# Will this change to a Trainium2 kernel pass its check?

The kernel runs 3 model parts in a row (nomic, lumina, bloom560) on the 8 cores of one Trainium2 chip. It is written with Tile and Bass and kept as a source tree under src/, which a build step joins into one file. The check builds it, runs it in the instruction-level simulator with the race detector on, and compares the outputs with a reference. The source before the change passes.

## The change

~~~diff
--- a/src/lumina/bound.py
+++ b/src/lumina/bound.py
@@ -11,15 +11,18 @@
     return [(core.t["l_gains"][:, i, :], core.ins[f"lumina_g_{n}n"].unsqueeze(0)) for i, n in enumerate("qk")]
 def stretch(core):
     t, v = core.t, core.nc.vector
-    core.stream.need(v, "l_tables", "params")
+    core.stream.need(v, "l_tables")
     flat = t["l_cs"][:, :, :, :].rearrange("p n b c -> p n (b c)")
-    bound.stretch(core, t["l_bound"]["columns"][:, 0:1], t["l_nat"][:, 0:2, :], flat[:, 0, :], flat[:, 1, :])
+    core.l_stretched = bound.stretch(core, t["l_bound"]["columns"][:, 0:1], t["l_nat"][:, 0:2, :], flat[:, 0, :], flat[:, 1, :])
+def lengths(core):
+    t, v = core.t, core.nc.vector
+    core.stream.need(v, "params")
     core.dve.by(v.tensor_mul(t["l_squares"][:, :, :], t["l_gains"][:, :, :], t["l_gains"][:, :, :])).wait(v)
     core.dve.by(v.tensor_reduce(t["l_lengths"][:, :], t["l_squares"][:, :, :], mybir.AxisListType.X, mybir.AluOpType.max)).wait(v)
-    return core.dve.by(v.tensor_scalar_mul(t["l_lengths"][:, :], t["l_lengths"][:, :], float(E)))
-def decide(core, bank, ready):
+    core.dve.by(v.tensor_scalar_mul(t["l_lengths"][:, :], t["l_lengths"][:, :], float(E)))
+def decide(core, bank):
     t = core.t["l_bound"]
-    bound.across(core, t, bank, 1, [ready])
+    bound.across(core, t, bank, 1, [core.l_stretched])
     lengths = core.t["l_lengths"]
     return bound.decide(core, t, t["tops"][:, 0:1], lengths[:, 0:1], lengths[:, 1:2])
 
--- a/src/lumina/ffn.py
+++ b/src/lumina/ffn.py
@@ -53,10 +53,10 @@
         dests.append((core.t["l_hidb"][:, m, :], lambda view: view[:, PAIR:PAIR + NEXT]))
     return units.lhsT("g", m), units.lhsT("u", m), dests
 FIRST = (4, 5, 0, 1)
-def first(core, units, ready, came, next_came):
+def first(core, units, ready, came, joined):
     t = core.t
-    parts = [(marks, [t[name][:, k, :] for k in range(KD)], columns, tiles) for marks, name, columns, tiles in (
-        (ready, "l_h2T_own", BLOCK, range(4)), ((came,), "l_h2T", BLOCK, range(4)), ((next_came,), "l_h2b", NEXT, range(2, 4)))]
+    parts = [(marks, [rhs[:, k, :] for k in range(KD)], rhs.shape[2], tiles) for marks, rhs, tiles in (
+        (ready, t["l_h2T_own"], range(4)), ((came,), t["l_h2T"], range(2)), ((joined,), t["l_H"][:, :, BLOCK:], range(2, 4)))]
     first_tiles(core, core.banks.ring(*TURNED, *OUT), [_tile(core, units, m) for m in FIRST], parts, core.l_silu)
     _spent(core, units, 2)
     _spent(core, units, 0)
--- a/src/lumina/flow.py
+++ b/src/lumina/flow.py
@@ -71,9 +71,8 @@
     b_att.loads(core)
     b_cache.projections(core, [*core.now(), y_came.left])
     l_ffn.start(core)
-    l_ffn.first(core, core.l_units, marks, came, next_came)
+    l_ffn.first(core, core.l_units, marks, came, joined)
     x2_came = l_out.share_x2(core, exchange)
-    joined.wait(pe)
     l_ffn.hidden(core, core.l_units, range(2, EARLY))
     parts_came = l_ffn.early(core, exchange, core.dve.mark())
     core.stream.quiet(parts_came)
--- a/src/lumina/fold.py
+++ b/src/lumina/fold.py
@@ -5,9 +5,9 @@
 from src.lumina.config import KD, KX
 PARTS = ((slice(0, 2), PAIR, 0), (slice(0, 2), SINGLE, 256), (slice(2, 3), slice(0, 192), 384))
 class Fold:
-    FIRST = 5
+    FIRST = 7
     def __init__(self, core):
-        self.core = core
+        self.core, self.done = core, 0
         self.ring = Ring(Slot(core.t["l_fold"][:, i, :, :]) for i in range(2))
     def between(self, m):
         core = self.core
@@ -15,9 +15,14 @@
             core.mod_ready = mod.vectors(core, self.came)
             for eng in (core.nc.scalar, core.nc.vector):
                 core.stream.need(eng, "l_wraw")
-        if 0 < m - self.FIRST <= KX:
-            self._weights(m - self.FIRST - 1)
-    def _weights(self, k):
+        elif m > self.FIRST:
+            self._weights()
+    def rest(self):
+        while self.done < KX:
+            self._weights()
+    def _weights(self):
+        k = self.done
+        self.done += 1
         core, t, v = self.core, self.core.t, self.core.nc.vector
         raw, plus = t["l_wraw"], t["l_plus"]
         tmp = self.ring.next()
--- a/src/lumina/inputs.py
+++ b/src/lumina/inputs.py
@@ -9,7 +9,7 @@
         p.halves(name, ins[f"lumina_g_{low}n"], ins[f"lumina_g_{high}n"])
 def tables(core):
     blocks = [((core.pid + s % 2) & 1) * 4 + xored(core.pid >> 1, s // 2) for s in range(8)]
-    core.stream.group("l_tables", [(core.t["l_cs"][:, n, s, :], core.ins[name][bass.ds(block * 128, 128), :])
+    core.stream.group("l_tables", [(core.t["l_cs"][16 * s:16 * (s + 1), n, :, :], core.ins[name][bass.ds(block * 128, 128), :].rearrange("(q j) c -> q j c", j=8))
                                    for s, block in enumerate(blocks) for n, name in enumerate(("lumina_cos", "lumina_sin"))])
 def modulation(core, firsts):
     view = core.ins["lumina_w_mod"].rearrange("(k p) c -> p k c", p=128)
--- a/src/lumina/prep.py
+++ b/src/lumina/prep.py
@@ -9,16 +9,18 @@
             out = t["l_nat"][:, :, 128 * n + 64 * r:128 * n + 64 * (r + 1)].rearrange("p b (c two) -> p b c two", two=2)
             mark = core.dve.by(v.tensor_copy(out, t["l_cs"][:, n, :, :].unsqueeze(3).to_broadcast([128, T // 128, 32, 2])))
     return mark
-def turn(core, ring, ready):
-    t, pe = core.t, core.nc.tensor
-    ready.wait(pe)
+def turn(core, ring):
+    t, pe, turned = core.t, core.nc.tensor, []
+    core.l_spread.wait(pe)
     for half in range(2):
         bank = ring.next()
         ps = half_words(bank.take(pe))
         moves = [(ps[:, 128 * (4 * n + i):128 * (4 * n + i + 1)], t["l_nat"][:, 4 * half + i, 128 * n:128 * (n + 1)])
                  for n in range(2) for i in range(4)]
-        done = core.pe.by(transposes(core, moves))
-        out = t["l_tabT"][:, :, 512 * half:512 * (half + 1)]
-        bank.give(core.on_act(out, ps.rearrange("p (n c) -> p n c", n=2), "Copy", (done,)))
-    return core.act.mark()
+        turned.append((bank, ps, core.pe.by(transposes(core, moves))))
+    return turned
+def keep(core, turned):
+    tab = core.t["l_tabT"][:, :, :].rearrange("p n (c j) -> p n j c", j=8)
+    for half, (bank, ps, done) in enumerate(turned):
+        bank.give(core.on_act(tab[:, :, 4 * half:4 * (half + 1), :], ps.rearrange("p (n j c) -> p n j c", n=2, j=4), "Copy", (done,)))
 
--- a/src/nomic/flow.py
+++ b/src/nomic/flow.py
@@ -32,6 +32,7 @@
 def bulk(core, came):
     core.stream.quiet(came)
     n_in.late(core)
+    l_in.tables(core)
 def small(core):
     for name in ("g_a", "b_a"):
         core.params.vector(f"n_{name}", core.ins[f"nomic_{name}"])
@@ -92,18 +93,22 @@
     small(core)
     l_in.modulation(core, (0, 4))
     att.guard(fork, [])
+    l_bound.stretch(core)
+    core.l_stretched.wait(v)
+    core.l_spread = l_prep.spread(core)
     arrived = n_att.send(core, exchange, att.run(n_att.UNITS, [valued], on_dve=range(4)))
     core.stream.quiet(arrived[-1])
     l_in.modulation(core, (8,))
-    l_in.projections(core)
     tiles = n_out.begin(core, arrived)
     core.params.turn(core.banks.slot[4])
     core.params.ready.wait(act)
     scond = l_mod.condition(core)
     core.pin_table()
     tiles = n_out.project(core, tiles, arrived)
+    turned = l_prep.turn(core, core.banks.ring(6, 7))
     marks = n_out.normalize(core, tiles)
     came = n_out.send(core, exchange, marks)
+    l_prep.keep(core, turned)
     core.l_units = l_ffn.Units(core)
     x1 = n_out.natural(core)
     fold = l_fold.Fold(core)
@@ -111,31 +116,26 @@
         columns = bank.view[:, UNIT:]
         fold.came = l_mod.share(core, exchange, bank, columns, l_mod.matvec(core, columns, scond))
         core.stream.quiet(came)
-        l_in.tables(core)
+        l_in.projections(core)
         core.stream.quiet(fold.came)
         n_in.down(core, free)
         core.l_units.fetch([("d", 0), ("d", 1), ("g", 1)], core.now())
     def between(m):
         fold.between(m)
-        if m == 8:
-            core.l_bounded = l_bound.stretch(core)
-            core.l_bounded.wait(v)
-            core.l_spread = l_prep.spread(core)
-        if m == 10:
-            l_prep.turn(core, core.banks.ring(0, 1), core.l_spread)
-        if m == 11:
-            core.l_bounded = l_bound.decide(core, core.banks.slot[2], core.l_bounded)
+        if m == 5:
+            l_bound.lengths(core)
+        if m == 6:
+            core.l_bounded = l_bound.decide(core, core.banks.slot[2])
     hid = n_ffn.hidden(core, marks, came, modulate, between)
     b_cache.load_keys(core, [core.pe.mark()])
     fed = core.pe.mark()
     main_came = n_ffn.sibling(core, exchange, hid)
+    fold.rest()
     core.stream.quiet(main_came)
     core.l_units.load(2, [fed])
     core.pin_table()
     x1.wait(pe)
     y_main = n_fin.normalize(core, 0, MAIN, "main", *n_ffn.own(core, "main", main_came))
-    banks = core.banks.ring(0, 1, 2, 3)
-    turned = [b_cache.turn(core, banks, 4, True)]
     xn = l_hand.normalize(core, y_main)
     rest_came = n_ffn.share_rests(core, exchange, n_ffn.rests(core))
     l_fold.biases(core)
@@ -143,8 +143,9 @@
     near = l_hand.share_near(core, exchange, own)
     far = l_hand.share_far(core, exchange, near)
     l_fold.keep_biases(core)
-    for i, two in enumerate((5, 6, 7, 3, 2, 1, 0)):
-        turned.append(b_cache.turn(core, banks, two, i % 3 == 1))
+    banks, turned = core.banks.ring(0, 1, 2, 3), []
+    for i, two in enumerate((4, 5, 6, 7, 3, 2, 1, 0)):
+        turned.append(b_cache.turn(core, banks, two, i % 3 == 2))
         if i < 6:
             l_fold.gate_row(core, i)
         if i == 3:
--- a/src/nomic/out_proj.py
+++ b/src/nomic/out_proj.py
@@ -35,7 +35,7 @@
     moved = scales(core, mo, few, EPS, stats(core, mo, few, halves, done))
     agg = stats(core, big, MAIN, *tiles[1])
     ready = [[scaled(core, mo, few, t[f"n_xhat_{rest}"][0:few, HALF * j:HALF * (j + 1)], halves[j], moved, True) for j in range(2)]]
-    core.warm(core.banks.slot[6], 4)
+    core.warm(core.banks.slot[4], 2)
     moved, halves = scales(core, big, MAIN, EPS, agg), tiles[1][0]
     ready.append([scaled(core, big, MAIN, t[f"n_xhat_{main}"][:, HALF * j:HALF * (j + 1)], halves[j], moved, j) for j in range(2)])
     for n in range(2):
@@ -45,11 +45,12 @@
     ps = [half_words(b.take(pe))[:, 0:KD // 2 * BLOCK].rearrange("p (k c) -> p k c", c=BLOCK) for b in banks]
     for (rows, at, name), marks in zip(ROWS, ready):
         for j in range(2):
-            core.warm(core.banks.slot[6], name == "main" and j == 0)
+            core.warm(core.banks.slot[0], 2 * (name == "main" and j == 0))
             marks[j].wait(pe)
             turned = core.pe.by(transposes(core, [(ps[k % 2][:, k // 2, at:at + rows], t[f"n_xhat_{name}"][0:rows, 128 * k:128 * (k + 1)])
                                                   for k in range(KD // 2 * j, KD // 2 * (j + 1))]))
     turned.wait(v)
+    core.warm(core.banks.slot[0], 3)
     marks = []
     for k in range(KD):
         out, gain, bias = t["n_x1T"][:, 0, k, :], core.params.col("n_g_a", k), core.params.col("n_b_a", k)
~~~

## Review

The diff moves stretch, spread and the table turn far earlier in src/nomic/flow.py and writes l_cs, l_nat, l_bound, l_tabT, l_fold and l_squares at new times. Where in src/ is each of these tiles, and l_H, l_h2b, l_wraw and l_gains, placed and used?

~~~text
$ grep -rnE 'l_cs|l_nat|l_bound\b|l_tabT|l_squares|l_lengths|l_gains|l_fold"|l_H"|l_h2b|l_wraw|l_plus' src
src/nomic/flow.py:7:from src.lumina import bound as l_bound
src/nomic/flow.py:39:    core.params.load([*b_cache.vectors(core), *l_bound.gains(core)])
src/nomic/flow.py:121:            core.l_bounded = l_bound.stretch(core)
src/nomic/flow.py:127:            core.l_bounded = l_bound.decide(core, core.banks.slot[2], core.l_bounded)
src/lumina/flow.py:19:    fork = Fork(core, core.t["l_bound"]["flag"][:, :], [core.l_bounded])
src/lumina/inputs.py:12:    core.stream.group("l_tables", [(core.t["l_cs"][:, n, s, :], core.ins[name][bass.ds(block * 128, 128), :])
src/lumina/inputs.py:20:        core.stream.load("l_wraw", core.t["l_wraw"][:, i, :, :], core.ins[f"lumina_w_{n}"].rearrange("(k p) c -> p k c", p=128))
src/lumina/bound.py:6:    core.t["l_bound"] = bound.place(region, "l_bound")
src/lumina/bound.py:7:    region.take("l_gains", [1, 2, E], BF16)
src/lumina/bound.py:8:    region.take("l_squares", [1, 2, E], F32)
src/lumina/bound.py:9:    region.take("l_lengths", [1, 2], F32)
src/lumina/bound.py:11:    return [(core.t["l_gains"][:, i, :], core.ins[f"lumina_g_{n}n"].unsqueeze(0)) for i, n in enumerate("qk")]
src/lumina/bound.py:15:    flat = t["l_cs"][:, :, :, :].rearrange("p n b c -> p n (b c)")
src/lumina/bound.py:16:    bound.stretch(core, t["l_bound"]["columns"][:, 0:1], t["l_nat"][:, 0:2, :], flat[:, 0, :], flat[:, 1, :])
src/lumina/bound.py:17:    core.dve.by(v.tensor_mul(t["l_squares"][:, :, :], t["l_gains"][:, :, :], t["l_gains"][:, :, :])).wait(v)
src/lumina/bound.py:18:    core.dve.by(v.tensor_reduce(t["l_lengths"][:, :], t["l_squares"][:, :, :], mybir.AxisListType.X, mybir.AluOpType.max)).wait(v)
src/lumina/bound.py:19:    return core.dve.by(v.tensor_scalar_mul(t["l_lengths"][:, :], t["l_lengths"][:, :], float(E)))
src/lumina/bound.py:21:    t = core.t["l_bound"]
src/lumina/bound.py:23:    lengths = core.t["l_lengths"]
src/lumina/plan.py:16:    Region(core, P, P_FOLDED, (N_PREP, N_FFN)).take("l_wraw", [128, 3, KD, 64 * HEADS], BF16)
src/lumina/plan.py:19:    low.take("l_cs", [128, 2, T // 128, 32], BF16)
src/lumina/plan.py:21:    e.take("l_nat", [128, T // 128, 256], BF16, (N_PREP, N_FFN))
src/lumina/plan.py:24:    e.take("l_tabT", [128, 2, T], BF16)
src/lumina/plan.py:26:    Region(core, P_WORK, S, (N_FFN, N_FFN)).take("l_fold", [128, 2, 3, 64 * HEADS], F32)
src/lumina/plan.py:38:    e.take("l_h2b", [128, KD, NEXT], BF16)
src/lumina/plan.py:43:    e.take("l_h2b_own", [128, KD, NEXT], BF16)
src/lumina/plan.py:52:    s.take("l_plus", [128, 2, KD], F32)
src/lumina/plan.py:72:    b.take("l_H", [128, KD, PAIR + NEXT], BF16)
src/lumina/mod.py:25:        core.dve.by(v.tensor_scalar_add(t["l_plus"][:, i, :], flat[:, KD * j:KD * (j + 1)], 1.0))
src/lumina/fold.py:11:        self.ring = Ring(Slot(core.t["l_fold"][:, i, :, :]) for i in range(2))
src/lumina/fold.py:17:                core.stream.need(eng, "l_wraw")
src/lumina/fold.py:22:        raw, plus = t["l_wraw"], t["l_plus"]
src/lumina/fold.py:34:    raw, mod0 = t["l_wraw"], t["l_modb"]
src/lumina/fold.py:35:    core.stream.need(pe, "l_wraw")
src/lumina/ffn.py:59:        (ready, "l_h2T_own", BLOCK, range(4)), ((came,), "l_h2T", BLOCK, range(4)), ((next_came,), "l_h2b", NEXT, range(2, 4)))]
src/lumina/ffn.py:68:        mark = tile(core, gate, up, [t["l_H"][:, k, 0:width] for k in range(KD)], width, core.l_silu, dests, between)
src/lumina/out_proj.py:56:            out, gain, bias = t["l_h2T_own"][:, k, :], t["l_plus"][:, 1, k:k + 1], flat[:, 3 * KD + k:3 * KD + k + 1]
src/lumina/out_proj.py:72:    narrow = core.dve.by(v.tensor_copy(t["l_h2b_own"][:, :, :], t["l_h2T_own"][:, :, 0:NEXT]))
src/lumina/out_proj.py:73:    return came, exchange.post("l_h2b", _from_first(t["l_h2b"][:, :, :], t["l_h2b_own"][:, :, :]), [narrow])
src/lumina/out_proj.py:86:    core.dve.by(v.tensor_copy(t["l_H"][:, :, 0:BLOCK], t["l_h2T_own"][:, :, :]))
(47 lines in all)
~~~

The grep placed these tiles in src/lumina/plan.py: l_cs at line 19, l_nat at 21 with span (N_PREP, N_FFN), l_tabT at 24, l_wraw at 16, l_fold at 26, l_H at 72. The tables now load before the nomic attention, and stretch runs before its att.run. Which regions and phases hold these tiles, and which other tiles share their bytes?

~~~text
$ cat -n src/lumina/plan.py | sed -n '1,80p'
1	from src.common.arena import Region
2	from src.common.core import BF16, F32
3	from src.common.layout import END, F1, F2, FFN_STATE, KEYS, P, P_FOLDED, P_MOD, P_TABLES, P_WORK, S, W, WO
4	from src.common.norms import Moments
5	from src.common.stages import L_ATT, L_FFN, L_FIN, L_OUT, L_QKV, N_ATT, N_FFN, N_FIN, N_OUT, N_PREP, N_QKV
6	from src.lumina import bound
7	from src.lumina.config import BLOCK, D, EARLY, FT, HEADS, KD, KX, MODS, NEXT, PAIR, T
8	def place(core, low):
9	    w = Region(core, W, W + 9 * 6144, None)
10	    for i, first in enumerate((N_FFN, N_FFN, N_FIN, N_FIN, N_FIN, N_FIN, N_FFN, L_QKV, L_QKV)):
11	        w.take(f"l_kept{i}" if i < 2 else f"l_unit{i - 2}", [128, 3072], BF16, (first, L_FFN))
12	    w = Region(core, FFN_STATE + 18432, F2, (L_FFN, L_FFN))
13	    for i in range(7, 10):
14	        w.take(f"l_unit{i}", [128, 3072], BF16)
15	    Region(core, WO, F2, (L_QKV, L_OUT)).take("l_wo", [128, KD, D], BF16)
16	    Region(core, P, P_FOLDED, (N_PREP, N_FFN)).take("l_wraw", [128, 3, KD, 64 * HEADS], BF16)
17	    Region(core, P_FOLDED, P_MOD, (N_FFN, L_QKV)).take("l_wf", [128, KX, 3 * 64 * HEADS], BF16)
18	    Region(core, P_MOD, P_TABLES, (N_PREP, N_OUT)).take("l_wmod", [128, KD, MODS * 128], BF16)
19	    low.take("l_cs", [128, 2, T // 128, 32], BF16)
20	    e = Region(core, P_TABLES, S, (N_PREP, N_ATT))
21	    e.take("l_nat", [128, T // 128, 256], BF16, (N_PREP, N_FFN))
22	    Region(core, P_TABLES, S, (N_FIN, L_ATT)).take("l_m2", [128, D], BF16)
23	    e.life = (N_QKV, L_QKV)
24	    e.take("l_tabT", [128, 2, T], BF16)
25	    low.take("l_m5", [128, D], BF16)
26	    Region(core, P_WORK, S, (N_FFN, N_FFN)).take("l_fold", [128, 2, 3, 64 * HEADS], F32)
27	    Region(core, P_WORK, S, (N_FIN, N_FIN)).take("l_xn", [128, D // 2], BF16)
28	    Region(core, P_MOD, P_WORK, (N_FIN, L_QKV)).take("l_xnT", [128, 8, KX, BLOCK], BF16)
29	    core.t["l_rope_at"] = Region(core, P_WORK, P_TABLES, (L_QKV, L_QKV))
30	    at = W + 9 * 6144, F1 + 6144, P_WORK, P_WORK + 3072, P_WORK + 9216
31	    *core.t["l_probs_at"], core.t["l_sums_at"] = [Region(core, a, a + 2048, (L_ATT, L_ATT)) for a in at]
32	    o = Region(core, P_WORK, P_WORK + 10400, (L_OUT, L_OUT))
33	    o.take("l_xn2", [128, D], BF16)
34	    o.at += 3072
35	    Region(core, o.at, S, (L_FIN, L_FIN)).take("l_gated_y", [128, 512], F32)
36	    o.take("l_h2T_own", [128, KD, BLOCK], BF16, (L_OUT, L_FFN))
37	    e = Region(core, P + 16384, P_WORK, (L_OUT, L_FIN))
38	    e.take("l_h2b", [128, KD, NEXT], BF16)
39	    e.take("l_x2b", [128, 8, NEXT], F32)
40	    e.take("l_bparts", [128, 1024], BF16)
41	    e.take("b_oparts", [128, 1024], BF16)
42	    e.take("l_x2b_own", [128, 8, NEXT], F32)
43	    e.take("l_h2b_own", [128, KD, NEXT], BF16)
44	    e.life = (L_FFN, L_FIN)
45	    e.take("l_hidb", [128, EARLY, NEXT], BF16)
46	    e.take("l_silu", [128, 2, PAIR + NEXT], BF16)
47	    core.t["spare"] = e
48	    s = Region(core, S, END, (N_PREP, L_FIN))
49	    s.take("l_scond", [128, KD], BF16)
50	    s.take("l_modc", [128, MODS], F32)
51	    s.take("l_modT", [128, 8, MODS], F32)
52	    s.take("l_plus", [128, 2, KD], F32)
53	    s.take("l_modb", [128, 8 * MODS], BF16)
54	    s.take("l_bias", [128, 2, 3], F32)
55	    s.take("l_vbias", [1, 64 * HEADS], BF16)
56	    s.take("l_ones", [1, 128], BF16)
57	    core.t["l_mo"] = [Moments(s, f"l_mo{i}", 4) for i in range(2)]
58	    core.t["small"] = s
59	    bound.place(core, s)
60	    a = Region(core, F2, P, (L_QKV, L_ATT))
61	    a.take("l_KT", [128, HEADS, T], BF16)
62	    a.take("l_QT", [128, HEADS, T], BF16)
63	    a.take("l_V", [128, T // 128, HEADS, 128], BF16)
64	    a.life = (L_ATT, L_OUT)
65	    a.take("l_mixA", [128, T], BF16)
66	    a.take("l_mixB", [64, T], BF16)
67	    Region(core, F1 + 3072, WO, (L_QKV, L_OUT)).take("l_mixT", [128, KD, BLOCK], BF16)
68	    b = Region(core, F2, P, (L_OUT, L_FIN))
69	    b.take("l_x2", [128, D], F32)
70	    b.life = (L_OUT, L_FFN)
71	    b.take("l_h2T", [128, KD, BLOCK], BF16)
72	    b.take("l_H", [128, KD, PAIR + NEXT], BF16)
73	    g = Region(core, FFN_STATE, FFN_STATE + 18432, (L_FFN, L_FIN))
74	    g.take("l_rs", [128, D], BF16)
75	    g.take("l_y", [128, D], BF16)
76	    g.take("l_hidT", [128, FT, PAIR], BF16)
77	    g.take("l_part", [128, D], BF16)
~~~

src/lumina/plan.py gives l_nat and l_tabT bytes of the region from P_TABLES to S, l_fold the bytes from P_WORK, and l_cs the bytes of the low region passed in as an argument. Line 3 imports these names from src/common/layout.py. What offsets do P, P_FOLDED, P_MOD, P_WORK, P_TABLES and S have there?

~~~text
$ cat -n src/common/layout.py | sed -n '1,50p'
1	LOW, W, A, F1, WO, F2, P, S, END = 16512, 26624, 70400, 101248, 109568, 146432, 169728, 226304, 229368
2	P_FOLDED = P + 13824
3	P_MOD = P_FOLDED + 6912
4	P_WORK = P_MOD + 12288
5	P_TABLES = P_MOD + 27648
6	FFN_STATE = WO
7	KEYS = F1 - 16384
~~~

The place function in src/lumina/plan.py line 8 takes a low region that holds l_cs, while the diff now loads l_cs in bulk and reads it before n_att.send in src/nomic/flow.py. Which nomic tiles does the corresponding plan of the nomic side place, at which offsets and in which stages?

~~~text
$ cat -n src/nomic/plan.py | sed -n '1,75p'
1	from src.common.arena import Region
2	from src.common.core import BF16, F32
3	from src.common.layout import A, F1, F2, P, P_FOLDED, P_MOD, W, WO
4	from src.common.norms import Moments
5	from src.common.stages import L_OUT, N_ATT, N_FFN, N_FIN, N_OUT, N_PREP, N_QKV
6	from src.nomic.config import BLOCK, D, FT, HEADS, KD, OWN, REST, T, UNIT
7	def place(core):
8	    w = Region(core, W, A, (N_PREP, N_FFN))
9	    w.take("n_wqkv", [128, 3, KD, 64 * HEADS], BF16, (N_PREP, N_QKV))
10	    w.take("n_wo", [128, KD, D], BF16, (N_PREP, N_OUT))
11	    w.take("n_wg", [128, KD, FT * 128], BF16)
12	    Region(core, P_FOLDED, P_MOD, (N_PREP, N_QKV)).take("n_wB", [128, KD, 128], BF16)
13	    s = Region(core, w.at, A, (N_QKV, N_ATT))
14	    core.t["n_att_at"] = s
15	    u = Region(core, WO, F2, (N_ATT, N_FFN))
16	    u.take("n_wu", [128, KD, FT * 128], BF16)
17	    u.take("n_wd", [128, FT, D], BF16)
18	    a = Region(core, A, F1, (N_PREP, N_FIN))
19	    a.take("n_rows", [128, 4, D], BF16)
20	    a.take("n_x_main", [128, D], BF16, (N_PREP, N_OUT))
21	    a.take("n_x_rest", [REST, D], BF16, (N_PREP, N_OUT))
22	    core.t["n_mo"] = [Moments(a, f"n_mo{i}", 2) for i in range(2)]
23	    a.take("n_mixT", [128, KD, BLOCK], BF16, (N_ATT, N_OUT))
24	    a.take("n_mixA", [128, OWN], BF16, (N_ATT, N_OUT))
25	    a.take("n_mixB", [64, OWN], BF16, (N_ATT, N_OUT))
26	    a.take("n_x1_main", [128, D], BF16, (N_OUT, N_FIN))
27	    a.take("n_x1T", [128, 2, KD, BLOCK], BF16, (N_OUT, N_FFN))
28	    a.take("n_rs_main", [128, D], BF16, (N_FFN, N_FIN))
29	    for at, name, shape, dtype, first in ((A + 6144, "n_rs_rest", [REST, D], BF16, N_FFN), (A + 7680, "n_mid_rest0", [REST, D // 2], F32, N_FIN),
30	                                          (A + 9472, "n_x1_rest", [REST, D], BF16, N_FFN), (A + 11008, "n_mid_rest1", [REST, D // 2], F32, N_FIN),
31	                                          (F1 + 6144, "n_rest_high", [REST, D // 2], F32, N_FIN)):
32	        Region(core, at, at + 1536, (first, N_FIN)).take(name, shape, dtype)
33	    e = Region(core, F1, F2 + 1024, (N_PREP, N_QKV))
34	    e.take("n_xT", [128, 2, KD, OWN], BF16)
35	    e.take("n_tabT", [128, 2, T], BF16)
36	    core.t["n_rope_at"] = Region(core, e.at, e.at + 4608, (N_QKV, N_QKV))
37	    core.t["n_squares_at"] = [Region(core, e.at + at, e.at + at + 640, (N_QKV, N_QKV)) for at in (4608, 6144)]
38	    e.take("n_x_nat", [128, 10, D + 256], BF16, (N_PREP, N_PREP))
39	    e.at += 1024 + 2560
40	    e.take("n_cs", [128, 2, 10, 32], BF16, (N_PREP, N_PREP))
41	    k = Region(core, F2 + 1024, P, (N_PREP, N_ATT))
42	    k.take("n_KT", [128, HEADS, T], BF16)
43	    k.take("n_QT", [128, HEADS, OWN], BF16)
44	    k.take("n_V", [128, T // 128, HEADS, 128], BF16)
45	    k.take("n_stretch", [128, 2, 320], BF16, (N_PREP, N_QKV))
46	    core.t["n_sums_at"] = Region(core, k.at, P, (N_QKV, N_ATT))
47	    f = Region(core, F1, WO, (N_FIN, L_OUT))
48	    f.take("n_y_main", [128, D], BF16)
49	    f.take("n_y_rest", [REST, D], BF16)
50	    f.life = (N_OUT, N_OUT)
51	    f.take("n_xhat_main", [128, D], BF16)
52	    f.take("n_xhat_rest", [REST, D], BF16)
53	    h = Region(core, F2, P, (N_FFN, N_FFN))
54	    h.take("n_silu", [128, 2, UNIT], BF16)
55	    h.take("n_hidT", [128, FT, UNIT], BF16, (N_FFN, N_FIN))
56	    h.take("n_part_main", [128, D], BF16, (N_FFN, N_FIN))
57	    h.take("n_part_rest", [2 * REST, D], BF16, (N_FFN, N_FIN))
58	    h.life = (N_FIN, N_FIN)
59	    h.take("n_mid_main", [128, D], F32)
~~~

layout.py puts S 8192 bytes above P_TABLES, and src/nomic/plan.py puts n_wqkv, n_wo and n_wg in W to A; the sizes that need HEADS and KD are still unread. In the diff, decide now takes core.banks.slot[2] at m == 6. Which banks does n_ffn.hidden use, and when does it call modulate and between?

~~~text
$ cat -n src/nomic/ffn.py | sed -n '1,70p'
1	from src.common.glu import copy_out, first_tiles, tile
2	from src.common.mm import accumulate
3	from src.common.sems import Ring, Slot
4	from src.nomic.config import BLOCK, D, FT, KD, MAIN, REST, UNIT
5	HALF = D // 2
6	FIRST = 4
7	RESTS_AT = 7
8	OWN, SIB, RESTS = slice(0, MAIN), slice(MAIN, 2 * MAIN), slice(2 * MAIN, UNIT)
9	def _tile(core, m):
10	    t, dests = core.t, []
11	    for first, n, at in ((0, MAIN, 0), (MAIN, REST, 2 * MAIN)):
12	        cols = t["n_hidT"][:, m, at:at + 2 * n].rearrange("p (i j) -> p i j", j=n)
13	        dests.append((cols, lambda view, a=first, n=n: view.rearrange("p (i j) -> p i j", j=BLOCK)[:, :, a:a + n]))
14	    cols = slice(128 * m, 128 * (m + 1))
15	    return [*([t[name][:, k, cols] for k in range(KD)] for name in ("n_wg", "n_wu")), dests]
16	def hidden(core, ready, came, waiting, between):
17	    t, pe = core.t, core.nc.tensor
18	    core.stream.need(pe, "n_wg", "n_wu")
19	    core.glu_banks = core.banks.ring(4, 5, 6, 7)
20	    silu = Ring(Slot(t["n_silu"][:, i, :]) for i in range(2))
21	    parts = [(marks, [t["n_x1T"][:, s, k, :] for k in range(KD)], BLOCK, range(FIRST)) for s, marks in enumerate((ready, (came,)))]
22	    mark = first_tiles(core, core.banks.ring(4, 5, 6, 7, 0, 1, 2, 3), [_tile(core, m) for m in range(FIRST)], parts, silu, lambda: waiting(core.banks.slot[3]))
23	    rhs = [t["n_x1T"][:, :, k, :] for k in range(KD)]
24	    for m in range(FIRST, FT):
25	        mark = tile(core, *_tile(core, m)[:2], rhs, UNIT, silu, _tile(core, m)[2])
26	        between(m)
27	    return mark
28	def _down(core, which, rows, first, close, halves=range(2)):
29	    t, pe, out = core.t, core.nc.tensor, []
30	    for j in halves:
31	        cols = slice(HALF * j, HALF * (j + 1))
32	        ps = core.banks.slot[first + j].take(pe)[0:rows, 0:HALF]
33	        accumulate(core, ps, [(t["n_hidT"][:, k, which], t["n_wd"][:, k, cols]) for k in range(FT)], stop=close)
34	        out.append((ps, core.pe.by(core.last_matmul)))
35	    return out
36	def sibling(core, exchange, ready):
37	    t, marks = core.t, []
38	    core.stream.need(core.nc.tensor, "n_wd")
39	    ready.wait(core.nc.tensor)
40	    for j, (ps, done) in enumerate(_down(core, SIB, MAIN, 0, True)):
41	        marks.append(copy_out(core, j, t["n_part_main"][:, HALF * j:HALF * (j + 1)], ps, done))
42	        core.banks.slot[j].give(marks[-1])
43	    return exchange.post("n_rs_main", lambda r: [(r ^ 1, t["n_rs_main"][:, :], t["n_part_main"][:, :])], marks)
44	def rests(core):
45	    t, pe, ps = core.t, core.nc.tensor, core.banks.slot[RESTS_AT].take(core.nc.tensor)
46	    halves = [ps[64 * j:64 * j + 2 * REST, 0:HALF] for j in range(2)]
47	    for k in range(FT):
48	        for j, half in enumerate(halves):
49	            inst = pe.matmul(half, lhsT=t["n_hidT"][:, k, RESTS], rhs=t["n_wd"][:, k, HALF * j:HALF * (j + 1)], start=k == 0, stop=k == FT - 1)
50	    done = core.pe.by(inst)
51	    core.n_rests = [half[0:REST, :] for half in halves]
52	    return [core.on_act(t["n_part_rest"][REST:2 * REST, HALF * j:HALF * (j + 1)], half[REST:2 * REST, :], "Copy", (done,)) for j, half in enumerate(halves)]
53	def share_rests(core, exchange, marks):
54	    t = core.t
55	    return exchange.post("n_rs_rest", lambda r: [(r ^ 1, t["n_rs_rest"][:, :], t["n_part_rest"][REST:2 * REST, :])], marks)
56	def own(core, name, came):
57	    t, pe, rows = core.t, core.nc.tensor, MAIN if name == "main" else REST
58	    halves = [ps for ps, _ in _down(core, OWN, MAIN, 2, False)] if name == "main" else core.n_rests
59	    came.wait(pe)
60	    for j, ps in enumerate(halves):
61	        cols, ident = slice(HALF * j, HALF * (j + 1)), core.c["ident"][0:rows, 0:rows]
62	        pairs = [(ident, t[f"n_x1_{name}"][0:rows, cols]), (ident, t[f"n_rs_{name}"][0:rows, cols])]
63	        accumulate(core, ps, pairs, start=False, skip_group_check=name == "rest")
64	    return halves, core.pe.by(core.last_matmul)
65	def own_rest(core, came):
66	    (low, high), done = own(core, "rest", came)
67	    moved = core.on_act(core.t["n_rest_high"][:, :], high, "Copy", (done,))
68	    done.wait(core.nc.vector)
69	    return [low, core.t["n_rest_high"][:, :]], moved
~~~

For tiles 2 and 3 the diff merges the came and next_came parts of l_ffn.first into one part on l_H under the joined mark, keeps the came part on l_h2T for tiles 0 and 1, and drops joined.wait(pe) in src/lumina/flow.py. In src/lumina/ffn.py, how does first hand its parts to first_tiles, and what do hidden and the Units class wait for?

~~~text
$ cat -n src/lumina/ffn.py | sed -n '1,78p'
1	from concourse import bass
2	from src.common.exchange import parts_to_all
3	from src.common.glu import copy_out, first_tiles, tile, two_halves
4	from src.common.mm import accumulate
5	from src.common.sems import Ring, Slot
6	from src.common.topology import NEAR
7	from src.lumina.config import BLOCK, EARLY, FT, KD, NEXT, PAIR
8	from src.lumina.out_proj import OUT, TURNED
9	class Units:
10	    def __init__(self, core):
11	        t = core.t
12	        self.core, self.view, self.slot = core, {}, {}
13	        ring = [Slot(t[f"l_unit{i}"]) for i in range(10)]
14	        first = [("g", 2), ("u", 2), ("g", 0), ("u", 0), ("g", 1), ("u", 1)]
15	        self.order = first + [(n, j) for j in range(3, FT // 2) for n in "gu"] + [("d", j) for j in range(2, FT // 2)]
16	        self.place = {unit: ring[i % 10] for i, unit in enumerate(self.order)} | {("d", i): Slot(t[f"l_kept{i}"]) for i in range(2)}
17	    def load(self, count, after=()):
18	        units = self.order[:count]
19	        self.fetch(units, after)
20	    def fetch(self, units, after=()):
21	        first = ((self.core.pid >> 1) & 3) * 2
22	        for name, j in units:
23	            slot = self.place[name, j]
24	            at = ((first + j) & 7) * 256
25	            if name == "d":
26	                view = slot.view[:, :].rearrange("p (k c) -> p k c", k=2)
27	                src = self.core.ins["lumina_w_down"][bass.ds(at, 256), :].rearrange("(k p) c -> p k c", p=128)
28	            else:
29	                view = slot.view[:, :].rearrange("p (k c) -> p k c", k=KD)
30	                src = self.core.ins["lumina_w_gate" if name == "g" else "lumina_w_up"].rearrange("(k p) c -> p k c", p=128)[:, :, bass.ds(at, 256)]
31	            self.core.stream.load(f"l_{name}{j}", view, src, [*slot.owed, *after])
32	            self.view[name, j], self.slot[name, j] = view, slot
33	            if (name, j) in self.order:
34	                self.order.remove((name, j))
35	    def lhsT(self, name, m):
36	        if m % 2 == 0:
37	            self.core.stream.need(self.core.nc.tensor, f"l_{name}{m // 2}")
38	        return [self.view[name, m // 2][:, k, 128 * (m % 2):128 * (m % 2 + 1)] for k in range(KD)]
39	def start(core):
40	    t = core.t
41	    core.glu_banks = core.banks.ring(4, 5, 6, 7)
42	    core.l_silu = Ring(Slot(t["l_silu"][:, i, :]) for i in range(2))
43	    core.l_gated_y = Slot(t["l_gated_y"])
44	    core.l_down, core.side = core.banks.ring(0, 1, 4, 5), core.banks.ring(2, 3)
45	def _spent(core, units, j, load=True):
46	    for name in "gu":
47	        units.slot[name, j].give(core.pe.mark())
48	    if load:
49	        units.load(2)
50	def _tile(core, units, m):
51	    dests = [(core.t["l_hidT"][:, m, :], lambda view: view[:, 0:PAIR])]
52	    if m < EARLY:
53	        dests.append((core.t["l_hidb"][:, m, :], lambda view: view[:, PAIR:PAIR + NEXT]))
54	    return units.lhsT("g", m), units.lhsT("u", m), dests
55	FIRST = (4, 5, 0, 1)
56	def first(core, units, ready, came, next_came):
57	    t = core.t
58	    parts = [(marks, [t[name][:, k, :] for k in range(KD)], columns, tiles) for marks, name, columns, tiles in (
59	        (ready, "l_h2T_own", BLOCK, range(4)), ((came,), "l_h2T", BLOCK, range(4)), ((next_came,), "l_h2b", NEXT, range(2, 4)))]
60	    first_tiles(core, core.banks.ring(*TURNED, *OUT), [_tile(core, units, m) for m in FIRST], parts, core.l_silu)
61	    _spent(core, units, 2)
62	    _spent(core, units, 0)
63	def hidden(core, units, tiles, between=lambda: None):
64	    t = core.t
65	    for m in tiles:
66	        gate, up, dests = _tile(core, units, m)
67	        width = PAIR + NEXT if m < EARLY else PAIR
68	        mark = tile(core, gate, up, [t["l_H"][:, k, 0:width] for k in range(KD)], width, core.l_silu, dests, between)
69	        if m % 2:
70	            _spent(core, units, m // 2, m >= EARLY)
71	    return mark
72	def early(core, exchange, ready):
73	    t, pe = core.t, core.nc.tensor
74	    ready.wait(pe)
75	    core.stream.need(pe, "l_d0", "l_d1")
76	    units = core.l_units.view
77	    mark = two_halves(core, core.side.next(), NEXT, [t["l_hidb"][:, m, :] for m in range(EARLY)],
78	                      lambda cols: [units["d", m // 2][:, m % 2, cols] for m in range(EARLY)], t["l_bparts"][0:NEXT, :], t["l_m5"])
~~~

In src/nomic/ffn.py line 22 gives first_tiles banks 4 to 7 then 0 to 3, and waiting slot 3; line 24 runs later tiles on glu_banks 4 to 7, so slot 2 at m == 6 is a first-tiles bank. The diff also takes banks 6 and 7 before n_out.normalize and warms slots 4 and 0. Which banks do project, normalize and natural take and give?

~~~text
$ cat -n src/nomic/out_proj.py | sed -n '1,75p'
1	from src.common.banks import half_words
2	from src.common.mm import accumulate, transposes
3	from src.common.norms import scaled, scales, stats
4	from src.nomic.config import BLOCK, D, EPS, KD, MAIN, REST
5	HALF = D // 2
6	ROWS = ((REST, MAIN, "rest"), (MAIN, 0, "main"))
7	def _add(core, tiles, ks, **kw):
8	    t, marks = core.t, []
9	    for rows, at, cols, _, ps in tiles:
10	        accumulate(core, ps, [(t["n_mixT"][:, k, at:at + rows], t["n_wo"][:, k, cols]) for k in ks], start=False, **kw)
11	        marks.append(core.pe.by(core.last_matmul))
12	    return marks
13	def begin(core, arrived):
14	    t, pe, c = core.t, core.nc.tensor, core.c
15	    core.stream.need(pe, "n_wo", "n_x_own")
16	    tiles = []
17	    for n, (rows, at, name) in enumerate(ROWS):
18	        for j in range(2):
19	            tiles.append((rows, at, slice(HALF * j, HALF * (j + 1)), name, core.banks.slot[2 * n + j].take(pe)[0:rows, 0:HALF]))
20	    for rows, at, cols, name, ps in tiles:
21	        accumulate(core, ps, [(c["ident"][0:rows, 0:rows], t[f"n_x_{name}"][0:rows, cols])], stop=False)
22	    for m in arrived[:2]:
23	        m.wait(pe)
24	    _add(core, tiles, range(4), stop=False)
25	    return tiles
26	def project(core, tiles, arrived):
27	    for m in arrived[2:]:
28	        m.wait(core.nc.tensor)
29	    marks = _add(core, tiles, (4, 5))
30	    return [([tiles[2 * n][4], tiles[2 * n + 1][4]], marks[2 * n:2 * n + 2]) for n in range(2)]
31	def normalize(core, tiles):
32	    t, v, pe = core.t, core.nc.vector, core.nc.tensor
33	    (few, _, rest), (_, _, main) = ROWS
34	    (mo, big), (halves, done) = t["n_mo"], tiles[0]
35	    moved = scales(core, mo, few, EPS, stats(core, mo, few, halves, done))
36	    agg = stats(core, big, MAIN, *tiles[1])
37	    ready = [[scaled(core, mo, few, t[f"n_xhat_{rest}"][0:few, HALF * j:HALF * (j + 1)], halves[j], moved, True) for j in range(2)]]
38	    core.warm(core.banks.slot[6], 4)
39	    moved, halves = scales(core, big, MAIN, EPS, agg), tiles[1][0]
40	    ready.append([scaled(core, big, MAIN, t[f"n_xhat_{main}"][:, HALF * j:HALF * (j + 1)], halves[j], moved, j) for j in range(2)])
41	    for n in range(2):
42	        for j in range(2):
43	            core.banks.slot[2 * n + j].give(ready[n][j])
44	    banks = core.banks.slot[4], core.banks.slot[5]
45	    ps = [half_words(b.take(pe))[:, 0:KD // 2 * BLOCK].rearrange("p (k c) -> p k c", c=BLOCK) for b in banks]
46	    for (rows, at, name), marks in zip(ROWS, ready):
47	        for j in range(2):
48	            core.warm(core.banks.slot[6], name == "main" and j == 0)
49	            marks[j].wait(pe)
50	            turned = core.pe.by(transposes(core, [(ps[k % 2][:, k // 2, at:at + rows], t[f"n_xhat_{name}"][0:rows, 128 * k:128 * (k + 1)])
51	                                                  for k in range(KD // 2 * j, KD // 2 * (j + 1))]))
52	    turned.wait(v)
53	    marks = []
54	    for k in range(KD):
55	        out, gain, bias = t["n_x1T"][:, 0, k, :], core.params.col("n_g_a", k), core.params.col("n_b_a", k)
56	        if k % 2:
57	            marks.append(core.on_act(out, ps[1][:, k // 2, :], "Identity", (turned,), scale=gain, bias=bias))
58	        else:
59	            marks.append(core.dve.by(v.tensor_scalar(out, ps[0][:, k // 2, :], gain, bias, core.alu.mult, core.alu.add)))
60	        banks[k % 2].give(marks[-1])
61	    return marks
62	def natural(core):
63	    t, v = core.t, core.nc.vector
64	    core.stream.need(v, "n_rows")
65	    for rows, at, name in ROWS:
66	        hat, x1 = t[f"n_xhat_{name}"], t[f"n_x1_{name}"]
67	        core.dve.by(v.tensor_mul(x1[0:rows, :], hat[0:rows, :], t["n_rows"][0:rows, 0, :])).wait(v)
68	        mark = core.dve.by(v.tensor_add(x1[0:rows, :], x1[0:rows, :], t["n_rows"][0:rows, 1, :]))
69	    return mark
70	def send(core, exchange, marks):
71	    t = core.t
72	    return exchange.post("n_x1T", lambda r: [(r ^ 1, t["n_x1T"][:, 1, :, :], t["n_x1T"][:, 0, :, :])], marks[-2:])
~~~

src/lumina/ffn.py lines 58 to 60 build the parts and hand them to first_tiles with a silu ring, while nomic line 22 passes 8 banks for 4 tiles; both files import first_tiles from src/common/glu.py. How does first_tiles lay each part's columns, its start and stop flags and its waits, and when are the banks given back?

~~~text
$ cat -n src/common/glu.py | sed -n '1,75p'
1	from src.common.mm import accumulate
2	def tile(core, gate, up, rhs, width, silu, dests, between=lambda: None):
3	    pe = core.nc.tensor
4	    banks, done = [core.glu_banks.next(), core.glu_banks.next()], []
5	    for bank, weights in zip(banks, (gate, up)):
6	        ps = bank.take(pe)[:, 0:width]
7	        shaped = ps if len(rhs[0].shape) == 2 else ps.rearrange("p (a b) -> p a b", b=rhs[0].shape[-1])
8	        pairs = list(zip(weights, rhs))
9	        half = len(pairs) // 2
10	        accumulate(core, shaped, pairs[:half], stop=False)
11	        between()
12	        done.append(core.pe.by(accumulate(core, shaped, pairs[half:], start=False)))
13	        between()
14	    return _activate(core, banks, done, width, silu, dests)
15	def _activate(core, banks, done, width, silu, dests):
16	    v, s = core.nc.vector, silu.next()
17	    s.take(core.nc.scalar)
18	    act = core.on_act(s.view[:, 0:width], banks[0].view[:, 0:width], "Silu", (done[0],))
19	    banks[0].give(act)
20	    done[1].wait(v)
21	    act.wait(v)
22	    for out, pick in dests:
23	        mark = core.dve.by(v.tensor_mul(out, pick(s.view[:, 0:width]), pick(banks[1].view[:, 0:width])))
24	    banks[1].give(mark)
25	    s.give(mark)
26	    return mark
27	def first_tiles(core, banks, tiles, parts, silu, between=lambda: None):
28	    pe, at = core.nc.tensor, [0] * len(tiles)
29	    slots = [[banks.next(), banks.next()] for _ in tiles]
30	    for n, (marks, rhs, width, which) in enumerate(parts):
31	        if n == 1:
32	            between()
33	        early = marks if len(marks) == len(rhs) else ()
34	        for m in marks[len(early):]:
35	            m.wait(pe)
36	        for i in which:
37	            done = []
38	            for lhsT, bank in zip(tiles[i], slots[i]):
39	                ps = bank.take(pe)[:, at[i]:at[i] + width]
40	                for k, operands in enumerate(zip(lhsT, rhs)):
41	                    if early:
42	                        early[k].wait(pe)
43	                    inst = accumulate(core, ps, [operands], start=k == 0, stop=k == len(rhs) - 1)
44	                done.append(core.pe.by(inst))
45	            at[i] += width
46	            if not any(i in later for *_, later in parts[n + 1:]):
47	                mark = _activate(core, slots[i], done, at[i], silu, tiles[i][2])
48	    return mark
49	def two_halves(core, bank, rows, lhsT, weights, out, gate=None):
50	    pe, v = core.nc.tensor, core.nc.vector
51	    ps = bank.take(pe)
52	    halves = [(ps[32 * j:32 * j + rows, :], weights(slice(512 * j, 512 * (j + 1)))) for j in range(2)]
53	    for k, a in enumerate(lhsT):
54	        for half, w in halves:
55	            accumulate(core, half, [(a, w[k])], start=k == 0, stop=k == len(lhsT) - 1)
56	    core.pe.by(core.last_matmul).wait(v)
57	    for j, (half, _) in enumerate(halves):
58	        cols = slice(512 * j, 512 * (j + 1))
59	        if gate is None:
60	            mark = core.dve.by(v.tensor_copy(out[:, cols], half))
61	        else:
62	            mark = core.dve.by(v.tensor_mul(out[:, cols], half, gate[32 * j:32 * j + rows, cols]))
63	    bank.give(mark)
64	    return mark
65	def copy_out(core, on_act, out, ps, done):
66	    if on_act:
67	        return core.on_act(out, ps, "Copy", (done,))
68	    done.wait(core.nc.vector)
69	    return core.dve.by(core.nc.vector.tensor_copy(out, ps))
~~~

src/common/glu.py line 45 advances a tile's columns by each part's width, so the merged part keeps tiles 2 and 3 at BLOCK plus the l_H remainder; lines 46 to 47 activate after a tile's last part, and lines 19 and 24 give each bank its releasing mark. The diff drops the lengths mark from decide. In src/common/bound.py, does a DVE wait cover l_lengths before decide reads it?

~~~text
$ cat -n src/common/bound.py | sed -n '1,70p'
1	from concourse import mybir
2	from src.common.core import BF16, F32
3	SCALE = 0.125
4	LIMIT = 35.0
5	SLACK = 1.1
6	def place(region, name):
7	    return dict(columns=region.take(f"{name}_columns", [128, 3], BF16), tops=region.take(f"{name}_tops", [1, 4], F32),
8	                flag=region.take(f"{name}_flag", [1, 1], mybir.dt.int32))
9	def across(core, t, bank, n, ready):
10	    pe, v = core.nc.tensor, core.nc.vector
11	    ps = bank.take(pe)[0:1, 0:128 * n]
12	    for m in ready:
13	        m.wait(pe)
14	    for i in range(n):
15	        inst = pe.matmul(ps[:, 128 * i:128 * (i + 1)], lhsT=t["columns"][:, i:i + 1], rhs=core.c["ident"], start=True, stop=True)
16	    core.pe.by(inst).wait(v)
17	    mark = core.dve.by(v.tensor_reduce(t["tops"][:, 0:n], ps.rearrange("o (n c) -> o n c", c=128), mybir.AxisListType.X, mybir.AluOpType.max))
18	    bank.give(mark)
19	    return mark
20	def decide(core, t, turn, one, two):
21	    v, product = core.nc.vector, t["tops"][:, 3:4]
22	    core.dve.mark().wait(v)
23	    core.dve.by(v.scalar_tensor_tensor(product, one, turn, two, core.alu.mult, core.alu.mult)).wait(v)
24	    core.dve.by(v.tensor_scalar(product, product, turn, (LIMIT / (SCALE * SLACK)) ** 2, core.alu.mult, core.alu.is_le)).wait(v)
25	    return core.dve.by(v.tensor_scalar(t["flag"][:, :], product, 0.0, None, core.alu.is_equal))
26	def stretch(core, out, scratch, cos, sin):
27	    v, one, two = core.nc.vector, scratch[:, 0, :], scratch[:, 1, :]
28	    for out_, tab in ((one, cos), (two, sin)):
29	        mark = core.dve.by(v.tensor_mul(out_, tab, tab))
30	    mark.wait(v)
31	    core.dve.by(v.tensor_add(one, one, two)).wait(v)
32	    return core.dve.by(v.tensor_reduce(out, one, mybir.AxisListType.X, mybir.AluOpType.max))
~~~

In src/nomic/out_proj.py normalize gives slots 0 to 3 at lines 41 to 43 and takes 4 and 5 at lines 44 to 45, so slots 6 and 7 stay with the turned table. The diff puts stretch and spread before n_att.send and fold.rest after sibling in src/nomic/flow.py. What do the engines and the stream queue wait for before n_att.send, and where do bulk and l_in.projections stand?

~~~text
$ cat -n src/nomic/flow.py | sed -n '24,103p'
24	    core.zeros_ready = core.dve.by(core.nc.vector.memset(core.t["zeros"][:, :], 0.0))
25	def begin(core, region):
26	    core.padded = n_att.surround(core)
27	    core.pin_table()
28	    consts.load(core, region, (1e-05, 1e-06), lambda: (n_in.early(core), n_in.projections(core), n_in.tables(core)))
29	    n_in.values(core)
30	    core.params = Params(core, region)
31	    core.t["n_bound"] = bound.place(region, "n_bound")
32	def bulk(core, came):
33	    core.stream.quiet(came)
34	    n_in.late(core)
35	def small(core):
36	    for name in ("g_a", "b_a"):
37	        core.params.vector(f"n_{name}", core.ins[f"nomic_{name}"])
38	    l_in.vectors(core)
39	    core.params.load([*b_cache.vectors(core), *l_bound.gains(core)])
40	def layer(core, exchange):
41	    pe, v, act = core.nc.tensor, core.nc.vector, core.nc.scalar
42	    core.warm(core.banks.slot[4], 18)
43	    core.ident_ready.wait(pe)
44	    prep.turn_x(core, core.banks.ring(5, 6, 7, 3))
45	    came = prep.share_x(core, exchange, [core.dve.mark(), core.act.mark()])
46	    n_qkv.gather_single(core)
47	    ready = [prep.tables(core, side) for side in range(2)]
48	    bulk(core, came)
49	    lengths = n_bound.Lengths(core, core.t["n_squares_at"], core.banks.slot[4])
50	    rope = Rope(core, core.t["n_rope_at"], UNIT, "halves", core.banks.ring(0, 1), core.banks.ring(2), lengths=lengths)
51	    kinds = {"k": n_qkv.keys_a, "q": n_qkv.queries_a, "s": n_qkv.single_b}
52	    jobs = [kinds[kind](core, int(chunk)) for kind, chunk in ("q0", "q1", "k0", "k1", "s0", "s1", "k2", "s2", "k3", "s3")]
53	    core.stream.need(pe, "w_q", "w_k")
54	    for m in came.own:
55	        m.wait(pe)
56	    core.warm(core.banks.slot[4], 5)
57	    rope.project(jobs[0])
58	    prep.turn_tables(core, core.banks.ring(2, 3), 0, ready[0])
59	    rope.project(jobs[1])
60	    core.cast()
61	    core.mark_all(pe, v)
62	    att = n_att.bound(core)
63	    vring, tiles = core.banks.ring(3, 5, 7), iter(range(10))
64	    for i, job in enumerate(jobs[2:]):
65	        if i == 4:
66	            came.wait(pe)
67	        if i == 0:
68	            lengths.sums(1)
69	        rope.run(job, 1)
70	        if i == 0:
71	            prep.turn_tables(core, core.banks.ring(6, 7), 1, ready[1])
72	            core.act.mark().wait(v)
73	        if i == 1:
74	            n_bound.stretch(core)
75	        if i % 2 == 0:
76	            n_qkv.value(core, vring, next(tiles))
77	        lengths.sums(1)
78	    n_qkv.value(core, vring, next(tiles))
79	    lengths.sums()
80	    longest = lengths.longest()
81	    turned = rope.flush()
82	    n_qkv.value(core, vring, next(tiles))
83	    decided = n_bound.decide(core, core.banks.slot[6], [longest])
84	    for kt in tiles:
85	        valued = n_qkv.value(core, vring, kt)
86	    turned.wait(pe)
87	    came.left.wait(v)
88	    core.padded.wait(pe)
89	    fork = Fork(core, core.t["n_bound"]["flag"][:, :], [decided])
90	    free = [*core.now(), came.left]
91	    n_in.up(core, free)
92	    small(core)
93	    l_in.modulation(core, (0, 4))
94	    att.guard(fork, [])
95	    arrived = n_att.send(core, exchange, att.run(n_att.UNITS, [valued], on_dve=range(4)))
96	    core.stream.quiet(arrived[-1])
97	    l_in.modulation(core, (8,))
98	    l_in.projections(core)
99	    tiles = n_out.begin(core, arrived)
100	    core.params.turn(core.banks.slot[4])
101	    core.params.ready.wait(act)
102	    scond = l_mod.condition(core)
103	    core.pin_table()
~~~

src/common/bound.py line 22 makes DVE wait for its own latest mark before decide reads l_lengths, which closes that hazard; line 48 of src/nomic/flow.py calls bulk after prep.share_x at line 45. Open hazards: l_cs bytes in low, slot 4 warmed while the params turn's result is read, the joined mark's cover of l_H, and l_tabT readers. Which lines define warm, low and joined?

~~~text
$ grep -rnE 'joined|\blow\b|LOW\b|def (guard|warm|quiet|group|need|turn)\b|"zeros"|"l_wf"|l_H"|l_tabT|\.take\((pe|self\.nc\.tensor|core\.nc\.tensor)\)$' src
src/bloom/attention.py:41:    ps = bank.take(pe)
src/bloom/attention.py:77:    ps = bank.take(pe)
src/bloom/cache.py:11:def turn(core, banks, two, on_act):
src/schedule.py:6:from src.common.layout import LOW, W
src/schedule.py:34:    region = Region(core, LOW, W, (N_PREP, END))
src/schedule.py:36:    region.take("zeros", [128, 512], BF16)
src/common/params.py:16:    def halves(self, name, low, high):
src/common/params.py:18:        if low is high:
src/common/params.py:19:            self.pairs.append((row.rearrange("o (a b) -> o a b", a=2), low.unsqueeze(0).unsqueeze(0).to_broadcast([1, 2, 64])))
src/common/params.py:21:            self.pairs += [(row[:, 0:64], low.unsqueeze(0)), (row[:, 64:128], high.unsqueeze(0))]
src/common/params.py:26:    def turn(self, bank):
src/common/arena.py:3:from src.common.layout import LOW
src/common/arena.py:4:BASE, TOP = LOW, 229368
src/common/arena.py:7:        assert nc.sbuf_base <= LOW, nc.sbuf_base
src/common/core.py:34:    def warm(self, bank, n, columns=512):
src/common/core.py:35:        ps = bank.take(self.nc.tensor)
src/common/core.py:38:            self.nc.tensor.matmul(ps[:, 0:columns], lhsT=self.t["zeros"][:, 0:128], rhs=self.t["zeros"][:, 0:columns], start=True, stop=True)
src/common/stream.py:15:    def group(self, name, pairs):
src/common/stream.py:21:    def quiet(self, *posts):
src/common/stream.py:23:    def need(self, eng, *names):
src/common/layout.py:1:LOW, W, A, F1, WO, F2, P, S, END = 16512, 26624, 70400, 101248, 109568, 146432, 169728, 226304, 229368
src/common/attention.py:25:    def guard(self, fork, ready):
src/common/attention.py:40:                    pair = slot.take(pe)
src/common/attention.py:51:                bank = slot.take(pe)
src/common/attention.py:80:        slot, zeros = self.wide.next(), self.core.t["zeros"]
src/common/attention.py:88:        pair = slot.take(core.nc.tensor)
src/common/glu.py:51:    ps = bank.take(pe)
src/nomic/flow.py:24:    core.zeros_ready = core.dve.by(core.nc.vector.memset(core.t["zeros"][:, :], 0.0))
src/nomic/bound.py:22:            self.bank.take(pe)
src/nomic/ffn.py:45:    t, pe, ps = core.t, core.nc.tensor, core.banks.slot[RESTS_AT].take(core.nc.tensor)
src/nomic/ffn.py:66:    (low, high), done = own(core, "rest", came)
src/nomic/ffn.py:69:    return [low, core.t["n_rest_high"][:, :]], moved
src/build.py:4:The walk starts at src/main.py. In the joined file each module's top-level names get the module's path as a prefix, so two
src/build.py:145:    def joined(self):
src/build.py:196:        out += LOADED[name].joined()
src/lumina/handover.py:11:def turn(core, banks, ready):
src/lumina/flow.py:67:    joined = l_out.join(core, came, next_came)
src/lumina/flow.py:76:    joined.wait(pe)
src/lumina/inputs.py:8:    for name, low, high in (("l_gain0", "q", "q"), ("l_gain1", "k", "k"), ("l_gain2", "q", "k")):
src/lumina/inputs.py:9:        p.halves(name, ins[f"lumina_g_{low}n"], ins[f"lumina_g_{high}n"])
(60 lines in all)
~~~

src/common/core.py line 35 makes warm take its bank; src/schedule.py line 34 opens a region LOW to W from N_PREP to END; joined comes from l_out.join at src/lumina/flow.py line 67. Still open: stretch stands between att.guard and att.run, and l_prep.turn takes banks 6 and 7 after attention. In src/common/attention.py, what does guard emit and how are its banks given back?

~~~text
$ cat -n src/common/attention.py | sed -n '8,87p'
8	MAXROW = slice(64, 65)
9	LAG = 2
10	def constants(KT, QT, V):
11	    return [(KT[64:128, :, :], -1.0), (QT[64:128, :, :], 0.0), (V[:, :, :, 64:128], 1.0)]
12	class Attention:
13	    def __init__(self, core, name, small, regions, sums_region, queries, unit, keys, firsts, products):
14	        self.core, self.name, self.unit, self.keys, self.firsts, self.banks = core, name, unit, keys, firsts, products
15	        self.tiles, self.query_tiles = keys // 128, queries // 128
16	        self.parts = ceil(keys / (2 * BANK))
17	        self.width = keys // (2 * self.parts)
18	        self.part = small.take(f"{name}_part", [128, 3, self.query_tiles, self.parts], F32)
19	        self.top = small.take(f"{name}_top", [128, 3, self.query_tiles], BF16)
20	        self.probs = Ring(Slot(region.take(f"{name}_p{i}", [128, 2, unit], BF16)) for i, region in enumerate(regions))
21	        self.sums = Slot(sums_region.take(f"{name}_sums", [64, unit], F32))
22	        self.scaled, self.exps, self.products = [], {}, {}
23	    def bind(self, KT, QT, V, dest):
24	        self.KT, self.QT, self.V, self.dest = KT, QT, V, dest
25	    def guard(self, fork, ready):
26	        with fork.body():
27	            for m in ready:
28	                m.wait(self.core.nc.tensor)
29	            self._maxima()
30	    def _maxima(self):
31	        core, pe, v, act = self.core, self.core.nc.tensor, self.core.nc.vector, self.core.nc.scalar
32	        pes, dves, acts = (Count(core.tc, f"{self.name}_max_{eng}") for eng in ("pe", "dve", "act"))
33	        wide, rows = core.banks.wide(*self.firsts), Ring(Slot(core.banks.slot[b].view) for b in self.banks)
34	        for slot, b in zip(rows.slots, self.banks):
35	            slot.give(*core.banks.slot[b].owed)
36	        for h in range(3):
37	            for q in range(self.query_tiles):
38	                for p in range(self.parts):
39	                    slot = wide.next()
40	                    pair = slot.take(pe)
41	                    for b in range(2):
42	                        at = (2 * p + b) * self.width
43	                        inst = accumulate(core, pair[:, b, 0:self.width], [(self.QT[:, h, 128 * q:128 * (q + 1)], self.KT[:, h, at:at + self.width])])
44	                    pes.by(inst).wait(v)
45	                    slot.give(dves.by(v.tensor_reduce(self.part[:, h, q, p:p + 1], pair[:, :, 0:self.width], mybir.AxisListType.XY, mybir.AluOpType.max)))
46	            dves.mark().wait(v)
47	            dves.by(v.tensor_reduce(self.top[:, h, :], self.part[:, h, :, :], mybir.AxisListType.X, mybir.AluOpType.max)).wait(pe)
48	            for first in range(0, self.query_tiles, BANK // 128):
49	                last = min(first + BANK // 128, self.query_tiles)
50	                slot = rows.next()
51	                bank = slot.take(pe)
52	                for q in range(first, last):
53	                    at = 128 * (q - first)
54	                    inst = pe.matmul(bank[0:1, at:at + 128], lhsT=self.top[:, h, q:q + 1], rhs=core.c["ident"], start=True, stop=True)
55	                pes.by(inst).wait(act)
56	                out, in_ = self.QT[MAXROW, h, 128 * first:128 * last], bank[0:1, 0:128 * (last - first)]
57	                slot.give(acts.by(act.activation(out, in_, mybir.ActivationFunctionType.Copy)))
58	        acts.mark().wait(pe)
59	    def run(self, units, valued, beside=(), on_dve=(), late=((), ())):
60	        self.units, self.valued, self.on_dve, n = units, valued, on_dve, self.tiles // 2
61	        steps = [(u, s) for u in range(len(units)) for s in range(n)]
62	        self.wide = self.core.banks.wide(*self.firsts)
63	        for i in range(len(steps) + LAG + 2):
64	            if i < len(steps):
65	                for m in late[1] if steps[i] == (late[0], 0) else ():
66	                    m.wait(self.core.nc.tensor)
67	                self._scores(*steps[i])
68	            if LAG <= i < len(steps) + LAG:
69	                if i >= len(steps):
70	                    self._fill(2 * (i + 1 - len(steps)))
71	                self._product(*steps[i - LAG])
72	            u, s = divmod(i - LAG - 1, n)
73	            if s == n - 1 and u >= 0:
74	                self._normalize(u)
75	                for f in beside[u] if u < len(beside) else ():
76	                    f()
77	        self.core.banks.unwide(self.wide)
78	        return self.scaled
79	    def _fill(self, n):
80	        slot, zeros = self.wide.next(), self.core.t["zeros"]
81	        ps = slot.take(self.core.nc.tensor)[:, 0, :]
82	        for _ in range(n):
83	            inst = self.core.nc.tensor.matmul(ps, lhsT=zeros[:, 0:128], rhs=zeros[:, :], start=True, stop=True)
84	        slot.give(self.core.pe.by(inst))
85	    def _scores(self, u, s):
86	        core, (h, j) = self.core, self.units[u]
87	        slot = self.wide.next()
~~~

src/common/attention.py lines 25 to 29 show that guard closes the fork body before returning, so stretch runs outside the branch; line 77 returns the wide banks through unwide, whose code was not read. The slot 4 give in params.turn and the full join remain unread. Will the changed kernel pass with these points weighed as open?

## Verdict

1. The table load, stretch and spread move before att.run of the nomic attention; turn and keep stand after it. src/lumina/plan.py:20-21 gives l_nat bytes from N_PREP. The hazard of a branch is closed: src/common/attention.py:26-29 ends fork.body inside guard, before stretch.
2. The l_cs layout changes: partition p and index j hold row 8p+j in the core's own block order, which keep writes back to column 8p+j. The values agree; stretch reduces over all columns.
3. decide no longer receives the lengths mark. src/common/bound.py:22 waits for the latest DVE mark before reading, which closes it.
4. Slot 2 at m == 6: src/nomic/ffn.py:19 and 24-25 run later tiles on banks 4 to 7; src/common/glu.py:19 and 24 give the first tiles' banks, and across takes slot 2.
5. Banks 6 and 7 stay with the turned table: normalize uses 4 and 5 (src/nomic/out_proj.py:44) and keep gives before hidden takes. warm takes its bank (src/common/core.py:35); slot 0 was given at out_proj.py:41-43. The give of slot 4 in params.turn is open.
6. first waits for joined, then reads l_H; glu.py:45 keeps the PSUM columns. src/lumina/flow.py:67 makes joined before first. That joined covers every copy is open, but it was the wait before hidden.
7. fold.rest finishes the remaining weights before biases; the l_fold to l_xn reuse at P_WORK (plan.py:26-27) is open and weighs most, likely ordered by later DVE marks. The outcome is likely a pass.

Forecast: passes.

## The check

~~~text
tile_stack_nomic_lumina_bloom560.py: 54 modules, 2516 lines
Relative error of output 0 in the simulator: 4.432e-03
Relative error of output 1 in the simulator: 5.051e-03
Relative error of output 2 in the simulator: 6.664e-03
1 passed
~~~

## What the pass rests on

The changed kernel passed, so the order of l_H's copies before the PE reads in l_ffn.first held, with joined the wait named in the diff. In src/lumina/out_proj.py, which engine writes each part of l_H in join, and which mark does it return?

~~~text
$ cat -n src/lumina/out_proj.py | sed -n '38,92p'
38	def normalize(core, banks):
39	    t, pe, v = core.t, core.nc.tensor, core.nc.vector
40	    mo, flat = t["l_mo"][1], t["l_modT"][:, :, :].rearrange("p r m -> p (r m)")
41	    core.dve.mark().wait(v)
42	    core.warm(core.banks.slot[TURNED[3]], 6)
43	    moved = scales(core, mo, 128, EPS, core.dve.by(v.bn_aggr(mo.mv[:, :], mo.raw[:, :, :])))
44	    turned, n = [], KD // 4
45	    for q, x2 in enumerate(banks):
46	        mark = scaled(core, mo, 128, t["l_xn2"][:, QUARTER * q:QUARTER * (q + 1)], x2, moved, q % 2)
47	        core.banks.slot[OUT[q]].give(mark)
48	        bank = core.banks.slot[TURNED[q]]
49	        ps = half_words(bank.take(pe))[:, 0:n * BLOCK].rearrange("p (k c) -> p k c", c=BLOCK)
50	        mark.wait(pe)
51	        turned.append((bank, ps, core.pe.by(transposes(core, [(ps[:, i, :], t["l_xn2"][:, 128 * (n * q + i):128 * (n * q + i + 1)]) for i in range(n)]))))
52	    marks = []
53	    for q, (bank, ps, done) in enumerate(turned):
54	        for i in range(n):
55	            k = n * q + i
56	            out, gain, bias = t["l_h2T_own"][:, k, :], t["l_plus"][:, 1, k:k + 1], flat[:, 3 * KD + k:3 * KD + k + 1]
57	            if q % 2:
58	                marks.append(core.on_act(out, ps[:, i, :], "Identity", (done, core.mod_ready), scale=gain, bias=bias))
59	            else:
60	                done.wait(v)
61	                marks.append(core.dve.by(v.tensor_scalar(out, ps[:, i, :], gain, bias, core.alu.mult, core.alu.add)))
62	        bank.give(marks[-1])
63	    return marks
64	def _from_first(dst, src):
65	    return lambda r: [(to, dst, src) for to in range(8)] if r == 0 else []
66	def share(core, exchange, marks):
67	    t, v = core.t, core.nc.vector
68	    last = [marks[KD * 3 // 4 - 1], marks[-1]]
69	    came = exchange.post("l_h2T", lambda r: [(r ^ 1, t["l_h2T"][:, :, :], t["l_h2T_own"][:, :, :])], last)
70	    for m in last:
71	        m.wait(v)
72	    narrow = core.dve.by(v.tensor_copy(t["l_h2b_own"][:, :, :], t["l_h2T_own"][:, :, 0:NEXT]))
73	    return came, exchange.post("l_h2b", _from_first(t["l_h2b"][:, :, :], t["l_h2b_own"][:, :, :]), [narrow])
74	def share_x2(core, exchange):
75	    t, pe, v = core.t, core.nc.tensor, core.nc.vector
76	    bank = core.side.next()
77	    ps = bank.take(pe)[:, 0:8 * NEXT].rearrange("p (k b) -> p k b", b=NEXT)
78	    for k in range(8):
79	        inst = pe.transpose(ps[:, k, :], strided(t["l_x2"][0:NEXT, 0:1024], k), core.c["ident_f32"][0:NEXT, 0:NEXT])
80	    core.pe.by(inst).wait(v)
81	    wide = core.dve.by(v.tensor_copy(t["l_x2b_own"][:, :, :], ps))
82	    bank.give(wide)
83	    return exchange.post("l_x2b", _from_first(t["l_x2b"][:, :, :], t["l_x2b_own"][:, :, :]), [wide])
84	def join(core, came, next_came):
85	    t, v = core.t, core.nc.vector
86	    core.dve.by(v.tensor_copy(t["l_H"][:, :, 0:BLOCK], t["l_h2T_own"][:, :, :]))
87	    came.wait(v)
88	    core.dve.by(v.tensor_copy(t["l_H"][:, :, BLOCK:2 * BLOCK], t["l_h2T"][:, :, :]))
89	    next_came.wait(v)
90	    return core.dve.by(v.tensor_copy(t["l_H"][:, :, 2 * BLOCK:], t["l_h2b"][:, :, :]))
~~~

In src/lumina/flow.py the diff hands joined to l_ffn.first and drops the later wait. Which PE waits on DVE stand between l_out.join at line 67 and the first part that reads l_H?

~~~text
$ cat -n src/lumina/flow.py | sed -n '52,82p'
52	    b_cache.values(core, core.now())
53	    att.guard(fork, [turned])
54	    gates = [partial(l_out.gate, core, k) for ks in l_att.ORDER for k in ks]
55	    for f in gates[:3]:
56	        f()
57	    scaled = att.run(l_att.UNITS, valued, [[], [], [], gates[3:6], gates[6:8], gates[8:]], on_dve=range(3), late=(2, [turned]))
58	    arrived, attended = l_att.send(core, exchange, scaled), core.now()
59	    x2 = l_out.project(core, arrived)
60	    projected = core.pe.mark()
61	    core.stream.quiet(*arrived)
62	    b_cache.up(core, attended)
63	    b_cache.down(core, [projected, y_came.left])
64	    marks = l_out.normalize(core, x2)
65	    came, next_came = l_out.share(core, exchange, marks)
66	    l_out.keep(core, arrived, x2)
67	    joined = l_out.join(core, came, next_came)
68	    b_att.prepare(core)
69	    core.stream.quiet(came, next_came)
70	    core.l_units.load(3, [projected])
71	    b_att.loads(core)
72	    b_cache.projections(core, [*core.now(), y_came.left])
73	    l_ffn.start(core)
74	    l_ffn.first(core, core.l_units, marks, came, joined)
75	    x2_came = l_out.share_x2(core, exchange)
76	    l_ffn.hidden(core, core.l_units, range(2, EARLY))
77	    parts_came = l_ffn.early(core, exchange, core.dve.mark())
78	    core.stream.quiet(parts_came)
79	    core.l_units.load(2)
80	    steps = bloom.layer(core, exchange, parts_came, x2_came)
81	    between = lambda: next(steps, None)
82	    hid = l_ffn.hidden(core, core.l_units, range(6, FT), between)
~~~

src/lumina/out_proj.py lines 86 to 90 make all three l_H copies DVE copies and return the last mark; first receives it at src/lumina/flow.py line 74. Line 69 puts quiet(came, next_came) before the units load. In src/common/stream.py, what do quiet, load and need make an engine wait for, and do they carry any DVE order to PE?

~~~text
$ cat -n src/common/stream.py | sed -n '1,45p'
1	from src.common.sems import Count
2	class Stream:
3	    def __init__(self, tc, eng, name, ring, landed):
4	        self.tc, self.eng, self.issued, self.landed = tc, eng, 0, landed
5	        self.counts = [Count(tc, f"{name}{i}") for i in range(ring)]
6	    def load(self, name, out, in_, after=()):
7	        count = self.counts[self.issued % len(self.counts)]
8	        self.issued += 1
9	        count.wait(self.eng, count.n)
10	        for m in after:
11	            m.wait(self.eng)
12	        mark = count.by(self.eng.dma_start(out=out, in_=in_), 16)
13	        self.landed.setdefault(name, []).append(mark)
14	        return mark
15	    def group(self, name, pairs):
16	        count = Count(self.tc, name)
17	        self.landed[name] = [[count.by(self.eng.dma_start(out=out, in_=in_), 16) for out, in_ in pairs][-1]]
18	    def hold(self, *marks):
19	        for m in marks:
20	            m.wait(self.eng)
21	    def quiet(self, *posts):
22	        self.hold(*posts, *(p.left for p in posts))
23	    def need(self, eng, *names):
24	        for name in names:
25	            for m in self.landed[name]:
26	                m.wait(eng)
~~~

It is open whether PE meets another wait on DVE between l_out.join and the l_H reads; src/lumina/flow.py line 68 calls b_att.prepare there. Which lines of src/bloom/attention.py hold prepare and loads and any wait on PE?

~~~text
$ grep -rnE 'def |wait\(|memset|dve\.by|need\(' src/bloom/attention.py
7:def prepare(core):
9:    core.dve.by(v.memset(t["b_Q"][:, :, :], 0.0))
10:    core.dve.by(v.memset(t["b_qk"][:, :, :, :], 0.0))
11:    core.dve.by(v.memset(t["b_one"][:, :], 1.0))
12:    core.dve.by(v.memset(t["b_ones"][:, :], 1.0))
13:def loads(core):
20:def bias(core):
22:    core.stream.need(v, "b_alibi", "b_slope")
24:    core.dve.by(v.tensor_mul(slope, t["b_slope"][:, 0:1], heads[:, 0:1])).wait(v)
25:    core.dve.by(v.scalar_tensor_tensor(slope, t["b_slope"][:, 1:2], heads[:, 64:65], slope, core.alu.mult, core.alu.add)).wait(v)
26:    core.dve.by(v.tensor_scalar_mul(slope, slope, -1.0)).wait(v)
27:    core.dve.by(v.tensor_scalar_mul(t["b_alibi"][:, :], t["b_alibi"][:, :], slope))
28:def scores(core):
30:    core.dve.mark().wait(v)
35:        core.dve.by(v.tensor_copy(flat[rows, B * h:B * h + 33 * (B - 1) + 1:33], q[rows, :]))
37:        ready = core.dve.by(v.tensor_mul(t["b_qk"][rows, :, h, :], four(q), four(k)))
42:    ready.wait(pe)
44:        m.wait(pe)
52:    done.wait(v)
53:    core.dve.by(v.scalar_tensor_tensor(sc[:, 0:PAST], ps, SCALE, t["b_alibi"][:, :], core.alu.mult, core.alu.add))
54:    mark = core.dve.by(v.tensor_scalar_mul(sc[:, PAST:PAST + 1], new, SCALE))
57:    mark.wait(v)
58:    top = core.dve.by(v.tensor_reduce(stat[:, TOP:TOP + 1], sc[:, 0:PAST + 1], mybir.AxisListType.X, mybir.AluOpType.max, negate=True))
60:    done.wait(v)
61:    core.dve.by(v.reciprocal(stat[:, INV:INV + 1], stat[:, SUM:SUM + 1])).wait(v)
62:    core.dve.by(v.tensor_mul(stat[:, NEW:NEW + 1], t["b_P"][:, PAST:PAST + 1], stat[:, INV:INV + 1])).wait(v)
64:        core.dve.by(v.tensor_scalar_mul(t["b_diag"][:, i, :], core.c["pick_f32"], stat[:, col:col + 1]))
66:def mix(core):
70:    core.p_ready.wait(pe)
73:    done.wait(v)
74:    turned = core.dve.by(v.tensor_copy(t["b_PT"][:, :, :], ps))
78:    core.stream.need(pe, "b_V")
79:    turned.wait(pe)
90:    done.wait(v)
92:    core.dve.by(v.tensor_copy(mid[:, :, :], spread.rearrange("p (i b) -> p i b", b=B))).wait(v)
93:    core.dve.by(v.tensor_mul(mid[:, 0, :], ps[:, 0:B], mid[:, 0, :]))
94:    mark = core.dve.by(v.tensor_mul(mid[:, 1, :], t["b_qkv"][:, 2, :], mid[:, 1, :]))
96:    mark.wait(v)
97:    core.mix_ready = core.dve.by(v.tensor_add(t["b_mixT"][:, :], mid[:, 0, :], mid[:, 1, :]))
~~~

src/common/stream.py lines 8 to 26 show that quiet and load wait on the stream's engine and need waits for landed loads; the prepare lines printed are DVE memsets without a PE wait. The last of three DVE copies into l_H gives joined. Does taking joined away from the third part, and leaving came, leave its PE reads unordered?

The changed l_ffn.first reads l_H from column BLOCK on in its third part, and the joined mark is the wait that holds PE until the DVE copies of src/lumina/out_proj.py lines 88 and 90 are done. Handing came in its place makes PE wait for the arrival of l_h2T, which says nothing of the DVE copies from l_h2T and l_h2b into l_H. PE can then read those columns with no order against the DVE writes, so the race detector should report a data race between them.

~~~diff
--- a/src/lumina/flow.py
+++ b/src/lumina/flow.py
@@ -71,7 +71,7 @@
     b_att.loads(core)
     b_cache.projections(core, [*core.now(), y_came.left])
     l_ffn.start(core)
-    l_ffn.first(core, core.l_units, marks, came, joined)
+    l_ffn.first(core, core.l_units, marks, came, came)
     x2_came = l_out.share_x2(core, exchange)
     l_ffn.hidden(core, core.l_units, range(2, EARLY))
     parts_came = l_ffn.early(core, exchange, core.dve.mark())
~~~

The check should fail with a RaceCondition on l_H between the DVE copies in join and the PE matmuls of first_tiles; if PE comes before a copy, likely a bad read of l_H instead.

~~~text
tile_stack_nomic_lumina_bloom560.py: 54 modules, 2516 lines
E   concourse.bass_interp.WorkerRaceCondition: Worker process crashed during simulation: 1 (exit code 1), 3 (exit code 1)
E   Worker 1 raised bass_rust.RaceCondition: Single-core race (core 0)
E   READ(timed_kernel/l_H_202) without proper synchronization with prior op WRITE(timed_kernel/l_H_202) which is DVE instruction #257, but this READ is only synchronized with DVE instructions through #254.
E   Prior Instruction I-3356 : DVE TensorCopy wait:S[l_h2T]>=16 out=[dt.bfloat16@timed_kernel/l_H_202_set+128:[[3264, 128], [272, 12], [1, 128]]] in=[dt.bfloat16@timed_kernel/l_h2T_201_set:[[1536, 128], [1, 1536]]]  update:S[dve]++1 layer=timed_kernel
E   Current Instruction I-3564 :  PE Matmult out=[dt.float32@psum_all_set+128:[[4096, 128], [1, 144]]] in=[dt.bfloat16@timed_kernel/l_H_202_set+128:[[3264, 128], [1, 144]], dt.bfloat16@timed_kernel/l_unit2_143_set:[[3072, 128], [1, 128]]] start_tensor_calc=True stop_tensor_calc=False tile_size=(128, 128) tile_position=(0, 0)  layer=timed_kernel
E   Prior WRITE AP: PhysicalAccessPattern(ap=[[3264, 128], [272, 12], [1, 128]], offset=128, dtype=dt.bfloat16, dynamic_ap_info=None, memref='timed_kernel/l_H_202', memsetref='timed_kernel/l_H_202_set', shape_register=None, bass_ap=None)
E   Current READ AP: PhysicalAccessPattern(ap=[[3264, 128], [1, 144]], offset=128, dtype=dt.bfloat16, dynamic_ap_info=None, memref='timed_kernel/l_H_202', memsetref='timed_kernel/l_H_202_set', shape_register=None, bass_ap=None)
E   Shadow view of prior WRITE:2185
E   Shadow view of current READ:2203
E   Prior Instruction Traceback:
E     File "test_sim_stack_nomic_lumina_bloom560.py", line 1161, in test_tile_stack_nomic_lumina_bloom560
E       _rtest()
E     File "test_sim_stack_nomic_lumina_bloom560.py", line 867, in test_tile_stack_nomic_lumina_bloom560
E       _ret = tile_stack_nomic_lumina_bloom560_kernel(tc, ins, outs)
E     File "src/main.py:8, in tile_stack_nomic_lumina_bloom560_kernel
E       schedule__run(tc, ins, outs)
E     File "src/schedule.py:45, in schedule__run
E       lumina_flow__layer(core, exchange, *nomic_flow__layer(core, exchange))
E     File "src/lumina/flow.py:67, in lumina_flow__layer
E       joined = lumina_out_proj__join(core, came, next_came)
E     File "src/lumina/out_proj.py:88, in lumina_out_proj__join
E       core.dve.by(v.tensor_copy(t["l_H"][:, :, lumina_config__BLOCK:2 * lumina_config__BLOCK], t["l_h2T"][:, :, :]))
E   Current Instruction Traceback:
E     File "test_sim_stack_nomic_lumina_bloom560.py", line 1161, in test_tile_stack_nomic_lumina_bloom560
E       _rtest()
E     File "test_sim_stack_nomic_lumina_bloom560.py", line 867, in test_tile_stack_nomic_lumina_bloom560
E       _ret = tile_stack_nomic_lumina_bloom560_kernel(tc, ins, outs)
E     File "src/main.py:8, in tile_stack_nomic_lumina_bloom560_kernel
E       schedule__run(tc, ins, outs)
E     File "src/schedule.py:45, in schedule__run
E       lumina_flow__layer(core, exchange, *nomic_flow__layer(core, exchange))
E     File "src/lumina/flow.py:74, in lumina_flow__layer
E       lumina_ffn__first(core, core.l_units, marks, came, came)
E     File "src/lumina/ffn.py:60, in lumina_ffn__first
E       common_glu__first_tiles(core, core.banks.ring(*lumina_out_proj__TURNED, *lumina_out_proj__OUT), [lumina_ffn___tile(core, units, m) for m in lumina_ffn__FIRST], parts, core.l_silu)
E     File "src/common/glu.py:43, in common_glu__first_tiles
E       inst = common_mm__accumulate(core, ps, [operands], start=k == 0, stop=k == len(rhs) - 1)
E     File "src/common/mm.py:4, in common_mm__accumulate
E       inst = core.nc.tensor.matmul(out, lhsT=lhsT, rhs=rhs, start=start and i == 0, stop=stop and i == last, **kw)
E   caused by RuntimeError: in instruction I-3564: OpDebugInfo(OpDebugInfoData { op_name: None, tensorizer_id: None, filename: Some("tile_stack_nomic_lumina_bloom560.py"), lineno: Some(340), bass_funcname: Some("common_mm__accumulate"), kernel_name: Some("test_tile_stack_nomic_lumina_bloom560:timed_kernel"), 
E   (The other workers' errors are in this exception's `raised`, and on stderr.)
1 failed
~~~

## Why

In the changed kernel, the third part of l_ffn.first reads l_H from column BLOCK on after PE waits for joined, the mark of the last of three DVE copies in join (src/lumina/out_proj.py lines 86 to 90). With came in its place at src/lumina/flow.py line 74, the check reported a RaceCondition on core 0: a PE matmul read l_H while synchronized with DVE only through #254, and the line 88 copy was #257. That run isolates the joined wait; the earlier table work, the banks, decide and fold.rest were not tested separately. In these runs the PE reads of l_H held where PE had waited for the mark of the last DVE copy into it, and failed where the arrival mark of l_h2T, the source of one copy, stood in its place.

Read before the verdict: src/lumina/plan.py:1-80, src/common/layout.py:1-50, src/nomic/plan.py:1-75, src/nomic/ffn.py:1-70, src/lumina/ffn.py:1-78, src/nomic/out_proj.py:1-75, src/common/glu.py:1-75, src/common/bound.py:1-70, src/nomic/flow.py:24-103, src/common/attention.py:8-87.
